# Will this change to a Trainium2 kernel pass its check?

The kernel runs 4 model parts in a row (lintf, samvit, mingru, tinystar) on the 8 cores of one Trainium2 chip. It is written with Tile and Bass and kept as a source tree under src/, which a build step joins into one file. The check builds it, runs it in the instruction-level simulator with the race detector on, and compares the outputs with a reference. The source before the change passes.

## The change

~~~diff
--- a/src/common/consts.py
+++ b/src/common/consts.py
@@ -5,7 +5,7 @@
 PLAN = pack("const", 0, (FIRST, LAST), [
     ("ident", (128, 128), BF16),
     ("flip", (128, 224), BF16),
-    ("eps", (128, 2), F32),
+    ("eps", (128, 3), F32),
     ("ones", (128, 1), BF16),
     ("stat", (128, 2, 6), F32),
     ("mean", (128, 2), F32),
@@ -15,7 +15,7 @@
     pool, ident, flip = p.pool, p.t("ident"), p.t("flip")
     a = pool.memset(ident, 0.0)
     p.ident_ready = pool.after(a).affine_select(ident, ident, [[-1, 128]], ALU.not_equal, 1.0, base=0, channel_multiplier=1)
-    for i, value in enumerate(EPS):
+    for i, value in enumerate((*EPS, 0.5)):
         p.eps_ready = pool.memset(p.t("eps")[:, i : i + 1], value)
     pool.memset(p.t("ones"), 1.0)
     a = pool.memset(flip, 0.0)
--- a/src/mingru/scan.py
+++ b/src/mingru/scan.py
@@ -9,8 +9,8 @@
     mf, mu, my = chain(p, f, over(t("m.wf")), [pieces.there, p.stream.mark("m.wf", "m.wu", "m.wy"), [p.bank[b].free for b in (4, 5, 6)]]), chain(p, u, over(t("m.wu"))), chain(p, y, over(t("m.wy")))
     th, keep, feed, trail, side = (t("m." + n) for n in ("th", "keep", "feed", "trail", "side"))
     a = p.act.after(mf, columns_ready).activation(th, f, FN.Tanh, bias=cols[:, C.SHIFTED : C.SHIFTED + 1], scale=0.5)
-    k = p.dve.after(a).tensor_scalar(keep, th, 0.5, 0.5, ALU.mult, ALU.add)
-    b = p.pool.after(a).tensor_scalar(feed, th, -0.5, 0.5, ALU.mult, ALU.add)
+    k = p.act.after(a).activation(keep, th, FN.Identity, bias=p.t("eps")[:, 2:3], scale=0.5)
+    b = p.dve.after(a).tensor_scalar(feed, th, -0.5, 0.5, ALU.mult, ALU.add)
     d = p.dve.after(mu, b).scalar_tensor_tensor(feed, u, cols[:, C.BIAS_U : C.BIAS_U + 1], feed, ALU.add, ALU.mult)
     s = p.act.after(my).activation(side, y, FN.Silu)
     p.bank[4].free, p.bank[5].free, p.bank[6].free = a, d, s
--- a/src/schedule.py
+++ b/src/schedule.py
@@ -88,11 +88,9 @@
             warm.spin(p, 1, 1)
             y2 = m_mlp.stage(p, trail)
             t_query.prepare(p, pieces.here)
-            q, k, v = t_query.stage(p, y2)
-            y2 = m_mlp.output(p)
+            q, k, hT = t_query.stage(p, y2)
             outs = [(slots.by_fours(p.gathered[name]), lambda rank, name=name: t("m." + name)) for name in ("y1", "y2")]
-            exchange.to_first(p, "y1y2", outs, [y1, y2])
-            mT = t_attend.stage(p, q, k, v)
+            mT = t_attend.stage(p, q, k, hT, lambda: exchange.to_first(p, "y1y2", outs, [y1, m_mlp.output(p)]))
             h2 = t_mlp.project(p, mT)
             h2s = exchange.gather(p, "h2s", t("t.h2s"), t("t.h2T").rearrange("p k r -> p (k r)"), h2)
             for name in p.gathered:
--- a/src/tinystar/attend.py
+++ b/src/tinystar/attend.py
@@ -1,8 +1,7 @@
 from src.common.isa import ALU, FN, XY
 from src.common.turn import bf16
 from src.tinystar import config as C
-from src.tinystar.query import keep_values, new_values
-from src.tinystar.residual import early
+from src.tinystar.query import keep_values, new_rows, new_values
 ODD = 321
 MIX = 3
 def scores(p, g, q, k):
@@ -55,10 +54,11 @@
         d = p.dve.after(k).tensor_copy(t("t.mT")[64 * par : 64 * par + 64, :, :], by_seq[:, :, 6 * par : 6 * par + 6].rearrange("p b j -> p j b"))
     bank.free = d
     return d
-def stage(p, q, k, v):
+def stage(p, q, k, hT, gap):
     groups = range(C.GROUPS)
     raw = [scores(p, g, q, k) for g in groups]
-    new = new_values(p, v)
+    new = new_values(p, new_rows(p, hT))
+    gap()
     tops = [highest(p, g, raw[g]) for g in groups]
     marks = [raised(p, g, tops[g]) for g in groups]
     kept = [keep_values(p, part) for part in new]
@@ -69,6 +69,5 @@
         values(p, g, by_keys[g], None, range(5))
     for g in groups:
         m = values(p, g, None, kept, (5,))
-    early(p)
     return collected(p, m, p.dve.after(marks[-1]).reciprocal(p.t("t.inv"), p.t("t.tot")))
 
--- a/src/tinystar/config.py
+++ b/src/tinystar/config.py
@@ -4,9 +4,9 @@
 TOTAL = 96
 VOID = -32768.0
 GROUPS, PER_GROUP, PAD = 3, 4, 32
-GAIN_A, BIAS_A, GAIN_M, BIAS_M, BIAS_Q, BIAS_UP = range(0, 36, 6)
+GAIN_A, BIAS_A, GAIN_M, BIAS_M, BIAS_Q, BIAS_O, BIAS_UP = range(0, 42, 6)
 ORDER = (0, 1, 2, 3, 0, 1)
 ROW_O, ROW_DOWN, ROW_K, ROW_V = range(4)
-TALL = ("g_a", "b_a", "g_m", "b_m", "b_q", "b_up")
+TALL = ("g_a", "b_a", "g_m", "b_m", "b_q", "b_o", "b_up")
 COLS = (slice(0, 512), slice(512, 768))
 
--- a/src/tinystar/mlp.py
+++ b/src/tinystar/mlp.py
@@ -1,5 +1,5 @@
 from src.common.gelu import up_gelu
-from src.common.isa import FN
+from src.common.isa import ALU, FN
 from src.common.mm import bias_row, chain
 from src.common.thin import rows_again, turned_product, view
 from src.common.turn import bf16
@@ -9,10 +9,10 @@
 from src.tinystar.residual import B, TURNED, banks
 def project(p, mT):
     t, bank = p.t, p.bank[TURNED]
-    x1 = view(bank, 6, B)
-    m = turned_product(p, bank, t("t.wo"), [(k, t("t.mT")[:, k, :]) for k in range(6)], B, 6, [mT, p.stream.mark("t.wo")], onto=True)
-    xb = p.dve.after(m).tensor_copy(t("t.xb"), x1)
-    bank.free = p.dve.tensor_copy(t("t.cg"), x1)
+    product = view(bank, 6, B)
+    m = turned_product(p, bank, t("t.wo"), [(k, t("t.mT")[:, k, :]) for k in range(6)], B, 6, [mT, p.stream.mark("t.wo")])
+    xb = p.dve.after(m, p.res).tensor_tensor(t("t.xb"), product, t("t.res"), ALU.add)
+    bank.free = p.dve.tensor_tensor(t("t.cg"), product, t("t.res"), ALU.add)
     h2 = norm(p, t("t.h2T"), t("t.cg"), t("t.xb"), range(6), C.GAIN_M, C.BIAS_M, xb, bank.free)
     p.act.engine.preload_act_table(FN.Gelu_apprx_tanh)
     return h2
--- a/src/tinystar/plan.py
+++ b/src/tinystar/plan.py
@@ -3,8 +3,8 @@
 FIRST, A, M, S = "l_attend", "t_attend", "t_mlp", "t_sum"
 PLAN = [
     *pack("const", 4608, ("s_attend", S), [
-        ("t.cols", (128, 34), F32),
-        ("t.tall", (33, 128), BF16),
+        ("t.cols", (128, 40), F32),
+        ("t.tall", (39, 128), BF16),
         ("t.sel", (12, 96), BF16),
         ("t.swap", (128, 128), BF16),
     ]),
@@ -49,6 +49,7 @@
         ("t.mix", (128, 3, 64), BF16),
         ("t.x1", (12, 768), BF16),
         ("t.hid", (128, 3, 96), BF16),
+        ("t.res", (128, 6, 12), F32),
     ]),
     *pack("w2", 0, (A, S), [
         ("t.pr", (128, 3, 2, 384), BF16),
--- a/src/tinystar/query.py
+++ b/src/tinystar/query.py
@@ -4,6 +4,7 @@
 from src.common.thin import layer_norm, over_rows, tile, view
 from src.common.vectors import columns
 from src.tinystar import config as C
+from src.tinystar.residual import early
 B = C.SEQS
 def ahead(p):
     t, pool = p.t, p.pool
@@ -13,7 +14,7 @@
     pool.tensor_copy(t("t.swap")[:, 0:64], t("ident")[:, 64:128])
     pool.tensor_copy(t("t.swap")[:, 64:128], t("ident")[:, 0:64])
     p.voids = pool.memset(t("t.void"), C.VOID)
-    pool.after(p.stream.mark("t.pick")).tensor_copy(t("t.sel"), t("t.pick"))
+    p.prepared = pool.after(p.stream.mark("t.pick")).tensor_copy(t("t.sel"), t("t.pick"))
 def prepare(p, free):
     pool, t = p.pool.after(free), p.t
     roots(p)
@@ -26,13 +27,14 @@
     t, cols = p.t, p.t("t.cols")
     x = t("m.yT")[:, :, 0:B]
     hT = norm(p, t("t.hT"), x, x, C.ORDER, C.GAIN_A, C.BIAS_A, y2)
+    p.res = early(p, y2)
     p.doubled = p.dve.after(p.stream.mark("t.wk")).tensor_copy(t("t.wk")[:, :, 1, :], t("t.wk")[:, :, 0, :])
     q, qb = None, p.bank[1]
     for j in range(6):
         q = chain(p, qb.ap[:, j * B : j * B + B], cols_by(t("t.hT"), t("t.wq"), tile(j)), [hT, p.stream.mark("t.wq0", "t.wq1"), qb.free])
     q = p.dve.after(q, p.bias_q).scalar_tensor_tensor(t("t.qT"), view(qb, 6, B), C.SCALE, over_rows(cols[:, C.BIAS_Q : C.BIAS_Q + 6], B), ALU.mult, ALU.add)
     qb.free = q
-    s = chain(p, p.bank[0].ap[:, 0 : 6 * B], [(t("t.swap"), t("t.qT").rearrange("p k r -> p (k r)"))], [q, p.bank[0].free])
+    s = chain(p, p.bank[0].ap[:, 0 : 6 * B], [(t("t.swap"), t("t.qT").rearrange("p k r -> p (k r)"))], [q, p.prepared, p.bank[0].free])
     swapped = view(p.bank[0], 6, B)
     marks = []
     for lo, even, odd in ((0, t("t.qT"), swapped), (64, swapped, t("t.qT"))):
@@ -40,7 +42,7 @@
             dst, part = t("t.qq")[lo : lo + 64, :, first : first + 6], src[lo : lo + 64, :, :].rearrange("p k r -> p r k")
             marks.append(p.act.after(s, p.zeros).copy(dst, part) if src is swapped else p.dve.after(s, p.zeros).tensor_copy(dst, part))
     p.bank[0].free = marks
-    return marks, new_key(p, hT), new_rows(p, hT)
+    return marks, new_key(p, hT), hT
 def new_key(p, hT):
     t, kb = p.t, p.bank[2]
     wk = t("t.wk").rearrange("p k a e -> p k (a e)")
--- a/src/tinystar/residual.py
+++ b/src/tinystar/residual.py
@@ -1,14 +1,14 @@
-from src.common.mm import bias_col
-from src.common.thin import onto_tiles, tile, view
+from src.common.isa import ALU
+from src.common.thin import over_rows
 from src.tinystar import config as C
 B = C.SEQS
 TURNED = 1
 PAIR = 2
 def banks(p, rows):
     return [p.pairs[PAIR][:rows, 0, :], p.pairs[PAIR][:rows, 1, 0:256]]
-def early(p):
-    t, bank = p.t, p.bank[TURNED]
-    x = lambda k: (t("ident"), t("m.yT")[:, C.ORDER[k], 0:B])
-    steps = [(k, *step) for k in range(6) for step in (x(k), bias_col(p, t("t.rows"), C.ROW_O, tile(k), B))]
-    return onto_tiles(p, view(bank, 6, B), steps, bank.free)
+def early(p, y2):
+    t = p.t
+    bias = t("t.cols")[:, C.BIAS_O : C.BIAS_O + 6]
+    p.pool.after(y2).tensor_tensor(t("t.res")[:, 0:4, :], t("m.yT")[:, :, 0:B], over_rows(bias[:, 0:4], B), ALU.add)
+    return p.pool.tensor_tensor(t("t.res")[:, 4:6, :], t("m.yT")[:, 0:2, 0:B], over_rows(bias[:, 4:6], B), ALU.add)
 
~~~

## Review

The diff moves new_rows out of query.stage into attend.stage and adds p.prepared and p.res in src/tinystar/query.py. Which banks, waits and tiles do stage, new_key, new_rows, new_values and keep_values use in that file, and what frees them?

~~~text
$ cat -n src/tinystar/query.py | sed -n '1,80p'
1	from src.common.isa import ALU
2	from src.common.mm import bias_col, bias_row, chain, cols_by, rows_by
3	from src.common.norm import roots
4	from src.common.thin import layer_norm, over_rows, tile, view
5	from src.common.vectors import columns
6	from src.tinystar import config as C
7	B = C.SEQS
8	def ahead(p):
9	    t, pool = p.t, p.pool
10	    m = columns(p, t("t.cols"), [(t("t.tall"), [tile(0)])], 3, p.stream.mark("t.vec"), p.act)
11	    bias = t("t.cols")[:, C.BIAS_Q : C.BIAS_Q + 6]
12	    p.bias_q = pool.after(m).tensor_scalar(bias, bias, C.SCALE, None, ALU.mult)
13	    pool.tensor_copy(t("t.swap")[:, 0:64], t("ident")[:, 64:128])
14	    pool.tensor_copy(t("t.swap")[:, 64:128], t("ident")[:, 0:64])
15	    p.voids = pool.memset(t("t.void"), C.VOID)
16	    pool.after(p.stream.mark("t.pick")).tensor_copy(t("t.sel"), t("t.pick"))
17	def prepare(p, free):
18	    pool, t = p.pool.after(free), p.t
19	    roots(p)
20	    p.zeros = pool.memset(t("t.qq"), 0.0)
21	def norm(p, out, x, xb, order, gain, bias, ready, x_ready=None):
22	    t, cols = p.t, p.t("t.cols")
23	    room = [t("t.c")[:, 0 : x.shape[1], :], t("t.sq")[:, 0 : x.shape[1], :], t("t.cg"), t("t.root")]
24	    return layer_norm(p, out, x, xb, order, cols[:, gain : gain + 6], cols[:, bias : bias + 6], room, C.EPS, p.bank[0], ready, x_ready)
25	def stage(p, y2):
26	    t, cols = p.t, p.t("t.cols")
27	    x = t("m.yT")[:, :, 0:B]
28	    hT = norm(p, t("t.hT"), x, x, C.ORDER, C.GAIN_A, C.BIAS_A, y2)
29	    p.doubled = p.dve.after(p.stream.mark("t.wk")).tensor_copy(t("t.wk")[:, :, 1, :], t("t.wk")[:, :, 0, :])
30	    q, qb = None, p.bank[1]
31	    for j in range(6):
32	        q = chain(p, qb.ap[:, j * B : j * B + B], cols_by(t("t.hT"), t("t.wq"), tile(j)), [hT, p.stream.mark("t.wq0", "t.wq1"), qb.free])
33	    q = p.dve.after(q, p.bias_q).scalar_tensor_tensor(t("t.qT"), view(qb, 6, B), C.SCALE, over_rows(cols[:, C.BIAS_Q : C.BIAS_Q + 6], B), ALU.mult, ALU.add)
34	    qb.free = q
35	    s = chain(p, p.bank[0].ap[:, 0 : 6 * B], [(t("t.swap"), t("t.qT").rearrange("p k r -> p (k r)"))], [q, p.bank[0].free])
36	    swapped = view(p.bank[0], 6, B)
37	    marks = []
38	    for lo, even, odd in ((0, t("t.qT"), swapped), (64, swapped, t("t.qT"))):
39	        for first, src in ((0, even), (6, odd)):
40	            dst, part = t("t.qq")[lo : lo + 64, :, first : first + 6], src[lo : lo + 64, :, :].rearrange("p k r -> p r k")
41	            marks.append(p.act.after(s, p.zeros).copy(dst, part) if src is swapped else p.dve.after(s, p.zeros).tensor_copy(dst, part))
42	    p.bank[0].free = marks
43	    return marks, new_key(p, hT), new_rows(p, hT)
44	def new_key(p, hT):
45	    t, kb = p.t, p.bank[2]
46	    wk = t("t.wk").rearrange("p k a e -> p k (a e)")
47	    k = chain(p, kb.ap[:, 0:B], cols_by(t("t.hT"), wk, tile(0)) + [bias_col(p, t("t.rows"), C.ROW_K, tile(0), B)], [hT, p.doubled, kb.free])
48	    kb.free = p.act.after(k).copy(t("t.kT")[64:128, :, 2, 64], kb.ap[64:128, 0:B])
49	    return kb.free
50	def new_rows(p, hT):
51	    t, vb = p.t, p.bank[3]
52	    steps = rows_by(t("t.hT"), t("t.wv"), slice(0, 64)) + [bias_row(p, t("t.rows"), C.ROW_V, slice(0, 64), B)]
53	    v = chain(p, vb.ap[:B, 0:64], steps, [hT, vb.free, p.stream.mark("t.wv")])
54	    vb.free = p.act.after(v).copy(t("t.vnew"), vb.ap[:B, 0:64])
55	    return vb.free
56	def new_values(p, v):
57	    t, marks = p.t, []
58	    for bank, seqs in ((0, range(0, 8)), (1, range(8, B))):
59	        for b in seqs:
60	            lane = p.pe.after(v, p.bank[bank].free)
61	            out = p.bank[bank].ap[64:65, (b % 8) * 64 : (b % 8) * 64 + 64]
62	            m = (lane if b == seqs[-1] else lane.quiet).matmul(out, t("ident")[:B, b : b + 1], t("t.vnew"), start=True, stop=True)
63	        marks.append((bank, seqs, m))
64	    return marks
65	def keep_values(p, part):
66	    bank, seqs, m = part
67	    src = p.bank[bank].ap[64:65, 0 : 64 * len(seqs)].rearrange("p (b e) -> p b e", e=64)
68	    dst = p.t("t.vn")[64:65, seqs[0] : seqs[-1] + 1, 5, :]
69	    p.bank[bank].free = p.act.after(m, p.stream.mark("t.vn0", "t.vn1", "t.vn2")).copy(dst, src)
70	    return p.bank[bank].free
~~~

query.py lines 50 to 64 show new_rows using bank 3 and freeing it at the copy into t.vnew, and new_values writing banks 0 and 1 after p.bank[bank].free. The diff calls new_rows after scores in src/tinystar/attend.py. Which banks do scores, highest and raised hold there, and does scores record anything that bank 3's new chain would wait for?

~~~text
$ cat -n src/tinystar/attend.py | sed -n '1,75p'
1	from src.common.isa import ALU, FN, XY
2	from src.common.turn import bf16
3	from src.tinystar import config as C
4	from src.tinystar.query import keep_values, new_values
5	from src.tinystar.residual import early
6	ODD = 321
7	MIX = 3
8	def scores(p, g, q, k):
9	    t, pair = p.t, p.pairs[1 + g]
10	    for s in range(C.PER_GROUP):
11	        b, out = C.PER_GROUP * g + s, slice(C.PAD * s, C.PAD * s + C.PAD)
12	        for half in range(2):
13	            lo = 64 * half
14	            lane = p.pe.after(q, k, p.bank[2 + 2 * g].free, p.bank[3 + 2 * g].free)
15	            lane.quiet.matmul(pair[out, half, 0:384], t("t.qq")[lo : lo + 64, b, :], t("t.kT")[lo : lo + 64, b, :, :].rearrange("p i n -> p (i n)"), start=True, stop=True)
16	    ones = t("ident")[0:1, 0:1].to_broadcast([1, 128])
17	    return p.pe.after(p.voids).matmul(pair[:, 1, ODD:384], ones, t("t.void"), start=False, stop=True, skip_group_check=True)
18	def highest(p, g, m):
19	    return p.dve.after(m).tensor_reduce(p.t("t.top")[:, g : g + 1], p.pairs[1 + g][:, :, 0:384], XY, ALU.max, negate=True)
20	def raised(p, g, top):
21	    t, pair = p.t, p.pairs[1 + g]
22	    m = p.act.after(top).activation(t("t.pr")[:, g, :, :], pair[:, :, 0:384], FN.Exp, bias=t("t.top")[:, g : g + 1], accum_out=t("t.tot")[:, g : g + 1])
23	    p.bank[2 + 2 * g].free = p.bank[3 + 2 * g].free = m
24	    return m
25	def weights(p, g, m):
26	    t, bank = p.t, p.bank[2 + 2 * g]
27	    dst = bf16(bank)[:, 0:768].rearrange("p (j r) -> p j r", j=6)
28	    for j in range(6):
29	        lane = p.pe.after(m, bank.free)
30	        a = (j // 2) * 128
31	        k = (lane if j == 5 else lane.quiet).transpose(dst[:, j, :], t("t.pr")[:, g, j % 2, a : a + 128], t("ident"))
32	    bank.free = p.dve.after(k).tensor_copy(t("t.prT")[:, g, :, :], dst)
33	    return bank.free
34	def values(p, g, m, v, blocks):
35	    t, out = p.t, p.bank[MIX].ap[:, 64 * g : 64 * g + 64]
36	    for j in blocks:
37	        n = 128 if j < 5 else 65
38	        for s in range(C.PER_GROUP):
39	            b, rows = C.PER_GROUP * g + s, slice(C.PAD * s, C.PAD * s + C.PAD)
40	            lane = p.pe.after(m, p.stream.mark("t.vn0", "t.vn1", "t.vn2"), v if j == 5 else None, p.bank[MIX].free)
41	            last = j == 5 and s == 3 and g == C.GROUPS - 1
42	            r = (lane if last else lane.quiet).matmul(out[rows, :], t("t.prT")[:n, g, j, rows], t("t.vn")[:n, b, j, :], start=g == 0 and j == 0, stop=j == 5, skip_group_check=True)
43	    return r
44	def collected(p, m, inv):
45	    t, bank = p.t, p.bank[6]
46	    src = p.bank[MIX].ap[:, 0:192].rearrange("p (g e) -> p g e", g=3)
47	    d = p.dve.after(m, inv).tensor_tensor(t("t.mix"), src, t("t.inv").rearrange("p (g a) -> p g a", a=1).to_broadcast([128, 3, 64]), ALU.mult)
48	    p.bank[MIX].free = d
49	    dst = bf16(bank)[0:64, 0:384]
50	    for g in range(C.GROUPS):
51	        lane = p.pe.after(d, bank.free)
52	        k = (lane if g == 2 else lane.quiet).transpose(dst[:, 128 * g : 128 * g + 128], t("t.mix")[:, g, :], t("ident"))
53	    by_seq = dst.rearrange("p (b r) -> p b r", r=C.PAD)
54	    for par in range(2):
55	        d = p.dve.after(k).tensor_copy(t("t.mT")[64 * par : 64 * par + 64, :, :], by_seq[:, :, 6 * par : 6 * par + 6].rearrange("p b j -> p j b"))
56	    bank.free = d
57	    return d
58	def stage(p, q, k, v):
59	    groups = range(C.GROUPS)
60	    raw = [scores(p, g, q, k) for g in groups]
61	    new = new_values(p, v)
62	    tops = [highest(p, g, raw[g]) for g in groups]
63	    marks = [raised(p, g, tops[g]) for g in groups]
64	    kept = [keep_values(p, part) for part in new]
65	    by_keys = [weights(p, 0, marks[0])]
66	    for g in groups:
67	        if g < 2:
68	            by_keys.append(weights(p, g + 1, marks[g + 1]))
69	        values(p, g, by_keys[g], None, range(5))
70	    for g in groups:
71	        m = values(p, g, None, kept, (5,))
72	    early(p)
73	    return collected(p, m, p.dve.after(marks[-1]).reciprocal(p.t("t.inv"), p.t("t.tot")))
~~~

attend.py lines 9 to 17 show scores writing p.pairs[1 + g] after the free marks of banks 2 + 2 * g and 3 + 2 * g, and recording nothing on them. First hazard: new_rows may now write bank 3 over group 0's scores before highest reads them. Which bytes back p.pairs and p.bank, and where is bank 3 used elsewhere?

~~~text
$ grep -rnE 'pairs\b|\.psum|class Bank|p\.bank =|bank\[[0-9A-Za-z]|gap\(|early\(|def after|\.prepared|p\.res\b' src
src/tinystar/query.py:24:    return layer_norm(p, out, x, xb, order, cols[:, gain : gain + 6], cols[:, bias : bias + 6], room, C.EPS, p.bank[0], ready, x_ready)
src/tinystar/query.py:30:    q, qb = None, p.bank[1]
src/tinystar/query.py:35:    s = chain(p, p.bank[0].ap[:, 0 : 6 * B], [(t("t.swap"), t("t.qT").rearrange("p k r -> p (k r)"))], [q, p.bank[0].free])
src/tinystar/query.py:36:    swapped = view(p.bank[0], 6, B)
src/tinystar/query.py:42:    p.bank[0].free = marks
src/tinystar/query.py:45:    t, kb = p.t, p.bank[2]
src/tinystar/query.py:51:    t, vb = p.t, p.bank[3]
src/tinystar/query.py:60:            lane = p.pe.after(v, p.bank[bank].free)
src/tinystar/query.py:61:            out = p.bank[bank].ap[64:65, (b % 8) * 64 : (b % 8) * 64 + 64]
src/tinystar/query.py:67:    src = p.bank[bank].ap[64:65, 0 : 64 * len(seqs)].rearrange("p (b e) -> p b e", e=64)
src/tinystar/query.py:69:    p.bank[bank].free = p.act.after(m, p.stream.mark("t.vn0", "t.vn1", "t.vn2")).copy(dst, src)
src/tinystar/query.py:70:    return p.bank[bank].free
src/tinystar/total.py:4:    t, n, bank = p.t, C.TOTAL, p.bank[0]
src/tinystar/mlp.py:11:    t, bank = p.t, p.bank[TURNED]
src/tinystar/mlp.py:20:    t, bank = p.t, p.bank[2]
src/tinystar/mlp.py:26:        chain(p, out, steps, p.bank[4 + c].free, part="first")
src/tinystar/attend.py:9:    t, pair = p.t, p.pairs[1 + g]
src/tinystar/attend.py:14:            lane = p.pe.after(q, k, p.bank[2 + 2 * g].free, p.bank[3 + 2 * g].free)
src/tinystar/attend.py:19:    return p.dve.after(m).tensor_reduce(p.t("t.top")[:, g : g + 1], p.pairs[1 + g][:, :, 0:384], XY, ALU.max, negate=True)
src/tinystar/attend.py:21:    t, pair = p.t, p.pairs[1 + g]
src/tinystar/attend.py:23:    p.bank[2 + 2 * g].free = p.bank[3 + 2 * g].free = m
src/tinystar/attend.py:26:    t, bank = p.t, p.bank[2 + 2 * g]
src/tinystar/attend.py:35:    t, out = p.t, p.bank[MIX].ap[:, 64 * g : 64 * g + 64]
src/tinystar/attend.py:40:            lane = p.pe.after(m, p.stream.mark("t.vn0", "t.vn1", "t.vn2"), v if j == 5 else None, p.bank[MIX].free)
src/tinystar/attend.py:45:    t, bank = p.t, p.bank[6]
src/tinystar/attend.py:46:    src = p.bank[MIX].ap[:, 0:192].rearrange("p (g e) -> p g e", g=3)
src/tinystar/attend.py:48:    p.bank[MIX].free = d
src/tinystar/attend.py:72:    early(p)
src/tinystar/residual.py:8:    return [p.pairs[PAIR][:rows, 0, :], p.pairs[PAIR][:rows, 1, 0:256]]
src/tinystar/residual.py:9:def early(p):
src/tinystar/residual.py:10:    t, bank = p.t, p.bank[TURNED]
src/tinystar/keys.py:6:        bank = p.bank[banks[n % len(banks)]]
src/samvit/mlp.py:12:    return [p.pairs[pair][:, 0, :], p.pairs[pair][:, 1, 0:256]]
src/samvit/mlp.py:13:def early(p, mT):
src/samvit/mlp.py:19:        chain(p, out, steps, [p.bank[2].free, p.bank[3].free, p.stream.mark("s.own")], part="first")
src/samvit/mlp.py:26:    row = p.pairs[RESIDUAL][:, :, :].rearrange("p a f -> p (a f)")[:, 0:768]
src/samvit/mlp.py:29:    xn = centred_halves(p, t("s.xn"), p.pairs[RESIDUAL][:, :, :], t("mean"), root, negated, shift, m)
src/samvit/mlp.py:36:            m = scaled(p, lane, t("s.h2T")[:, k, :], bf16(p.bank[bank])[:, n * 128 : n * 128 + 128],
src/samvit/mlp.py:38:        p.bank[bank].free = m
src/samvit/mlp.py:43:    p.bank[2 * RESIDUAL].free = p.bank[2 * RESIDUAL + 1].free = xh
(107 lines in all)
~~~

That list was cut at 40 of 107 lines and did not show where p.pairs and p.bank are made; query.py line 51 and attend.py line 9 do name bank 3 and pairs 1. Which lines create pairs and bank, and the per-engine handles whose after() carries the waits, under src/common?

~~~text
$ grep -rnE 'pairs|psum|class |def after|\.free =|self\.bank|def quiet' src/common
src/common/arena.py:34:class Arena:
src/common/arena.py:43:        self.pairs = [stack.enter_context(nc.psum_tensor(f"pair{i}", [128, 2, 512], F32)) for i in range(4)]
src/common/stream.py:5:class Batch:
src/common/stream.py:8:class Stream:
src/common/lanes.py:2:class Mark:
src/common/lanes.py:5:class Quiet:
src/common/lanes.py:10:class Lane:
src/common/lanes.py:17:    def after(self, *marks):
src/common/vectors.py:41:    p.bank[bank].free = out
src/common/gelu.py:17:        bank.free = marks[-1]
src/common/thin.py:38:    m = bank.free = root_of(p, root, bank.ap[:, 0:rows], 1.0 / (128 * tiles), eps, m)
src/common/thin.py:46:    bank.free = c
src/common/thin.py:52:    m = bank.free = root_of(p, root, bank.ap[:, 0:rows], 1.0 / n, eps, m)
src/common/exchange.py:7:class Sent:
src/common/program.py:5:class Bank:
src/common/program.py:7:        self.ap, self.free = ap, None
src/common/program.py:8:class Program:
src/common/program.py:18:        self.pairs = self.arena.pairs
src/common/program.py:19:        self.bank = [Bank(self.pairs[i // 2][:, i % 2, :]) for i in range(8)]
src/common/program.py:31:            for bank in self.bank:
src/common/program.py:32:                bank.free = None
src/common/elu.py:8:    bank.free = out_mark
~~~

program.py lines 18 and 19 make bank i the half i % 2 of pair i // 2, so bank 3 is pairs[1][:, 1, :], which scores fills for group 0 at columns 0 to 383; the overlap is real. Whether the read in highest has any order against the new chain depends on after(): what do Mark, Lane and quiet in lanes.py wait on and increment?

~~~text
$ cat -n src/common/lanes.py | sed -n '1,60p'
1	EPOCH = [0]
2	class Mark:
3	    def __init__(self, sem, count):
4	        self.sem, self.count, self.epoch = sem, count, EPOCH[0]
5	class Quiet:
6	    def __init__(self, lane):
7	        self.lane = lane
8	    def __getattr__(self, op):
9	        return lambda *args, **how: self.lane.issue(op, False, args, how)
10	class Lane:
11	    def __init__(self, name, engine, sem):
12	        self.name, self.engine, self.sem = name, engine, sem
13	        self.quiet = Quiet(self)
14	        self.begin()
15	    def begin(self):
16	        self.count, self.covered, self.seen, self.touched = 0, True, {}, {}
17	    def after(self, *marks):
18	        for m in marks:
19	            if isinstance(m, (list, tuple)):
20	                self.after(*m)
21	            elif m is not None and m.epoch == EPOCH[0] and self.seen.get(id(m.sem), 0) < m.count:
22	                self.engine.wait_ge(m.sem, m.count)
23	                self.seen[id(m.sem)] = m.count
24	        return self
25	    def issue(self, op, marked, args, how):
26	        for a in (*args, *how.values()):
27	            tensor = getattr(a, "tensor", None)
28	            if tensor is not None and tensor.name not in self.touched:
29	                self.touched[tensor.name] = a
30	        inst = getattr(self.engine, op)(*args, **how)
31	        self.covered = marked
32	        if not marked:
33	            return None
34	        inst.then_inc(self.sem, 1)
35	        self.count += 1
36	        return Mark(self.sem, self.count)
37	    def __getattr__(self, op):
38	        return lambda *args, **how: self.issue(op, True, args, how)
~~~

The gap call of the diff runs m_mlp.output and exchange.to_first between new_values and highest. What do lines 1 to 80 of src/schedule.py place ahead of that point?

~~~text
$ cat -n src/schedule.py | sed -n '1,80p'
1	from contextlib import ExitStack
2	from src.common import consts, exchange, norm, outputs, slots, warm
3	from src.common.isa import ALU, FN
4	from src.common.program import Program
5	from src.lintf import attend as l_attend
6	from src.lintf import loads as l_loads
7	from src.lintf import mix as l_mix
8	from src.lintf import mlp as l_mlp
9	from src.lintf import plan as l_plan
10	from src.mingru import config as m_config
11	from src.mingru import loads as m_loads
12	from src.mingru import mlp as m_mlp
13	from src.mingru import plan as m_plan
14	from src.mingru import scan as m_scan
15	from src.mingru import windows as m_windows
16	from src.samvit import attend as s_attend
17	from src.samvit import loads as s_loads
18	from src.samvit import mlp as s_mlp
19	from src.samvit import plan as s_plan
20	from src.samvit import scores as s_scores
21	from src.tinystar import attend as t_attend
22	from src.tinystar import keys as t_keys
23	from src.tinystar import loads as t_loads
24	from src.tinystar import mlp as t_mlp
25	from src.tinystar import plan as t_plan
26	from src.tinystar import query as t_query
27	from src.tinystar import total as t_total
28	PLAN = [*consts.PLAN, *slots.PLAN, *l_plan.PLAN, *s_plan.PLAN, *m_plan.PLAN, *t_plan.PLAN]
29	def fill(p, core):
30	    s_small, s_weights = s_loads.batches(p, core)
31	    m_small, gates, m_wo, m_mlp_weights = m_loads.batches(p)
32	    t_small, keys, values, t_first, t_late = t_loads.batches(p, core)
33	    for small in (s_small, m_small, t_small):
34	        p.stream.park(small)
35	    for batches in (s_weights, gates, keys, m_wo, m_mlp_weights, t_first, values, t_late):
36	        p.stream.add(batches)
37	def run(tc, ins, outs):
38	    with ExitStack() as stack, tc.manual_schedule():
39	        p = Program(tc, ins, outs, PLAN, stack)
40	        t, nc = p.t, p.nc
41	        p.stream.add(l_loads.batches(p))
42	        side = nc.vector.snap(nc.vector.partition_id() // 4)
43	        p.gathered = slots.gathered(p)
44	        with p.section("stack"):
45	            p.stream.through("l.rows2")
46	            core = nc.sync.partition_id()
47	            fill(p, core)
48	            norm.roots(p)
49	            consts.make(p)
50	            nc.gpsimd.remote_dma_hostgen_rebase()
51	            k, mine = l_attend.stage(p)
52	            states = exchange.gather(p, "states", t("l.states"), t("l.mine").rearrange("p j f -> p (j f)"), mine)
53	            s_attend.empty(p)
54	            p.stream.unpark("s.vec", "s.rows")
55	            p.stream.through("l.down1", after=states.here)
56	            parts = l_mlp.stage(p, l_mix.stage(p, k, states), lambda: s_attend.ahead(p), lambda: s_attend.prepare(p))
57	            norm.roots(p)
58	            rows, ready = l_mlp.send(p, 0, side, parts[0])
59	            p.stream.through("s.up2", after=rows.here)
60	            late = lambda: rest.append(l_mlp.send(p, 1, side, parts[1])[1])
61	            rest = []
62	            qk, v = s_attend.stage(p, l_mlp.output(p, 0, ready), late)
63	            folds = m_windows.prepare(p)
64	            mT = s_scores.stage(p, qk, v)
65	            (heads,) = exchange.swap(p, ("heads", t("s.other"), t("s.mT").rearrange("p j r -> p (j r)"), mT))
66	            p.stream.through("t.kn1", after=heads.here)
67	            s_mlp.early(p, mT)
68	            own = lambda rank: t("l.y")[:, 1 - rank // 4, :]
69	            other_work = lambda: exchange.to_first(p, "y0", [(slots.by_rank(p.gathered["y0"]), own)], l_mlp.output(p, 1, rest))
70	            halves, tails = s_mlp.stage(p, heads, other_work)
71	            p.stream.through("m.wo", after=halves.here)
72	            ready = m_windows.ahead(p)
73	            piece = m_windows.stage(p, folds, ready, halves.there)
74	            p.act.engine.preload_act_table(FN.Silu)
75	            pieces = exchange.gather(p, "pieces", t("m.pieces"), t("m.piece").rearrange("p k r -> p (k r)"), piece)
76	            p.stream.through("m.up", after=pieces.here)
77	            y1 = m_windows.rows(p, tails.there)
78	            t_query.ahead(p)
79	            p.dve.after(p.stream.mark("t.vec")).tensor_scalar(t("t.eighth"), t("t.rows")[0:2, :], 0.125, None, ALU.mult)
80	            t_keys.turn(p, range(0, 5), (4, 5, 6, 7))
~~~

lanes.py lines 17 to 24 show that after() waits for given marks alone; schedule.py lines 37 to 80 show a manual schedule. Second hazard: m_mlp.output now runs while scores hold banks 2 to 7. Which banks, engines and waits do stage and output of src/mingru/mlp.py use, and do they make DVE wait before highest?

~~~text
$ cat -n src/mingru/mlp.py | sed -n '1,60p'
1	from src.common import exchange
2	from src.common.isa import ALU, FN
3	from src.common.mm import bias_col, chain
4	from src.common.thin import onto_tiles, rms_norm, rows_again, tile, turned_product, view
5	from src.common.turn import bf16
6	from src.common.warm import spin
7	from src.mingru import config as C
8	RESIDUAL = 7
9	RING = ((1, 2), (3, 4))
10	HALF = 3
11	def rows_of(p, who):
12	    return view(p.bank[RESIDUAL], 4, C.BOTH)[:, :, who * C.ROWS : (who + 1) * C.ROWS]
13	def early(p, y1):
14	    t, bank = p.t, p.bank[RESIDUAL]
15	    steps = [(k, *step) for k in range(4) for step in ((t("m.y1")[:, tile(k)], t("m.order")), bias_col(p, t("m.rows"), 0, tile(k), C.ROWS))]
16	    return onto_tiles(p, rows_of(p, 0), steps, [y1, bank.free])
17	def stage(p, trail):
18	    t, rows, bank = p.t, C.ROWS, p.bank[RESIDUAL]
19	    x1, h2T = rows_of(p, 0), t("m.h2")[:, 0, :]
20	    steps = [(r, t("m.gT")[:, r, :]) for r in range(8)]
21	    m = turned_product(p, bank, t("m.wo"), steps, rows, 4, [trail.there, p.stream.mark("m.wo")], onto=True, pitch=C.BOTH)
22	    sq = p.act.after(m).activation(t("m.sq"), x1, FN.Square)
23	    spin(p, 1, 2)
24	    gain = t("m.cols")[:, C.GAIN_M : C.GAIN_M + 4]
25	    h2 = rms_norm(p, h2T.rearrange("p (k r) -> p k r", k=4), x1, t("m.sq"), gain, (t("m.xg"), t("m.root")), C.EPS, p.bank[0], sq)
26	    p.act.engine.preload_act_table(FN.Silu)
27	    (far,) = exchange.swap(p, ("m_h2", t("m.h2")[:, 1, :], h2T, h2))
28	    p.stream.through("t.wq1", after=far.here)
29	    spin(p, 1, 3)
30	    hid, both = [], t("m.h2").rearrange("p s (k r) -> p s k r", k=4)
31	    for c, (gb, ub) in enumerate(RING):
32	        for b, w in ((gb, t("m.gate")), (ub, t("m.up"))):
33	            for n in range(HALF):
34	                cols = slice(n * C.BOTH, (n + 1) * C.BOTH)
35	                m = chain(p, p.bank[b].ap[:, cols], [(w[:, k, tile(HALF * c + n)], both[:, :, k, :]) for k in range(4)], [h2, far.there, p.stream.mark("m.gate", "m.up"), p.bank[b].free])
36	            if b == gb:
37	                g = p.act.after(m).activation(t("m.sg")[:, HALF * c : HALF * c + HALF, :], view(p.bank[gb], HALF, C.BOTH), FN.Silu)
38	        hid.append(p.dve.after(m, g).tensor_tensor(t("m.hid")[:, HALF * c : HALF * c + HALF, :], view(p.bank[ub], HALF, C.BOTH), t("m.sg")[:, HALF * c : HALF * c + HALF, :], ALU.mult))
39	        p.bank[gb].free, p.bank[ub].free = g, hid[-1]
40	    steps = [(j, t("m.hid")[:, j, :], hid[j // HALF], p.stream.mark("m.down")) for j in range(2 * HALF)]
41	    m = turned_product(p, bank, t("m.down"), steps, C.BOTH, 4, onto=True)
42	    share = p.dve.after(m).tensor_copy(t("m.pT"), rows_of(p, 1))
43	    (swapped,) = exchange.swap(p, ("m_p", t("m.far"), t("m.pT").rearrange("p k r -> p (k r)"), share))
44	    p.stream.through("t.down", after=swapped.here)
45	    other = t("m.far").rearrange("p (k r) -> p k r", k=4)
46	    parts = [p.dve.after(swapped.there, share).tensor_tensor(t("m.yT")[:, :, s], x1[:, :, s], other[:, :, s], ALU.add) for s in (slice(0, C.CRIT), slice(C.CRIT, rows))]
47	    bank.free = parts[1]
48	    return parts[0]
49	def output(p):
50	    t, bank = p.t, p.bank[6]
51	    m = rows_again(p, bank, t("m.yT"), p.bank[RESIDUAL].free)
52	    bank.free = p.act.after(m).copy(t("m.y2"), bf16(bank, C.ROWS)[:, 0:512])
53	    return bank.free
~~~

src/mingru/mlp.py lines 49 to 53 show output writing bank 6, half 0 of pairs 3, so group 2's scores are overlaid as well; its copy is on ACT and no DVE work stands there. Third hazard: t.res, the wider t.cols and eps and the taller t.tall may overlap neighbours. What else does src/tinystar/plan.py place in those packs, and for which phases?

~~~text
$ cat -n src/tinystar/plan.py | sed -n '1,65p'
1	from src.common.arena import pack
2	from src.common.isa import BF16, F32
3	FIRST, A, M, S = "l_attend", "t_attend", "t_mlp", "t_sum"
4	PLAN = [
5	    *pack("const", 4608, ("s_attend", S), [
6	        ("t.cols", (128, 34), F32),
7	        ("t.tall", (33, 128), BF16),
8	        ("t.sel", (12, 96), BF16),
9	        ("t.swap", (128, 128), BF16),
10	    ]),
11	    *pack("const", 15616, (FIRST, S), [
12	        ("t.rows", (4, 768), BF16),
13	        ("t.eighth", (2, 768), BF16),
14	        ("t.pick", (12, 96), F32),
15	        ("t.void", (1, 63), BF16),
16	    ]),
17	    *pack("w4", 0, (FIRST, A), [
18	        ("t.kn", (128, 12, 6, 64), BF16),
19	        ("t.vn", (128, 12, 6, 64), BF16),
20	    ]),
21	    *pack("w4", 18432, ("s_mlp", A), [("t.kT", (128, 12, 3, 128), BF16)]),
22	    *pack("w1", 36864, ("m_scan", A), [
23	        ("t.wq", (128, 6, 768), BF16),
24	        ("t.wk", (128, 6, 2, 64), BF16),
25	        ("t.wv", (128, 6, 64), BF16),
26	    ]),
27	    *pack("w2", 20480, ("m_scan", S), [
28	        ("t.wo", (128, 6, 768), BF16),
29	        ("t.up", (128, 6, 384), BF16),
30	        ("t.down", (128, 3, 768), BF16),
31	    ]),
32	    *pack("act", 2048, (A, S), [
33	        ("t.c", (128, 6, 12), F32),
34	        ("t.sq", (128, 6, 12), BF16),
35	        ("t.cg", (128, 6, 12), F32),
36	        ("t.root", (128, 12), F32),
37	        ("t.hT", (128, 6, 12), BF16),
38	        ("t.xb", (128, 6, 12), BF16),
39	        ("t.qT", (128, 6, 12), BF16),
40	        ("t.vnew", (12, 64), BF16),
41	        ("t.top", (128, 3), F32),
42	        ("t.tot", (128, 3), F32),
43	        ("t.inv", (128, 3), F32),
44	        ("t.mT", (128, 6, 12), BF16),
45	        ("t.h2T", (128, 6, 12), BF16),
46	    ]),
47	    *pack("act", 4096, (A, S), [
48	        ("t.qq", (128, 12, 32), BF16),
49	        ("t.mix", (128, 3, 64), BF16),
50	        ("t.x1", (12, 768), BF16),
51	        ("t.hid", (128, 3, 96), BF16),
52	    ]),
53	    *pack("w2", 0, (A, S), [
54	        ("t.pr", (128, 3, 2, 384), BF16),
55	        ("t.prT", (128, 3, 6, 128), BF16),
56	    ]),
57	    *pack("w2", 9216, (M, S), [
58	        ("t.part", (96, 768), BF16),
59	        ("t.y", (96, 96), BF16),
60	    ]),
61	]
~~~

src/mingru/mlp.py lines 49 to 53 use bank 6 through rows_again and an ACT copy. The gap call passes that result to exchange.to_first, which now stands before highest. Does src/common/exchange.py put a DVE instruction or a DVE wait into to_first that would order highest after the new PE writes?

~~~text
$ cat -n src/common/exchange.py | sed -n '1,75p'
1	from concourse.libnrt import CoreAddress, get_dma_mask_from_physical, logical_to_physical_core_id
2	from concourse.replica_groups import get_cc_xor_peer_info
3	from src.common.isa import GROUP
4	from src.common.lanes import Mark
5	CORES_PER_NODE = 128
6	TO_FIRST = 4 * 16 + 4 * 8
7	class Sent:
8	    def __init__(self, here, there):
9	        self.here, self.there = here, there
10	def _semaphores(p, name):
11	    return [p.tc.alloc_semaphore(f"{name}_{end}", fresh=True) for end in ("in", "out")]
12	def _track(p, arrived, n, dst, sent, m, src):
13	    p.foreign += [(arrived, n, dst), (sent, m, src)]
14	    return Sent(Mark(sent, m), Mark(arrived, n))
15	def flat(marks):
16	    if isinstance(marks, (list, tuple)):
17	        return [m for part in marks for m in flat(part)]
18	    return [] if marks is None else [marks]
19	def _broadcast(p, name, dst, src, ready, **how):
20	    arrived, sent = _semaphores(p, name)
21	    pool, last = p.nc.gpsimd, flat(ready)
22	    p.pool.after(last[:-1])
23	    if not p.entered:
24	        how["bir_kernel_barrier"], p.entered = GROUP, True
25	    trigger = pool.remote_dma_broadcast_einops(dst, src, remote_sem=arrived, local_sem=sent, **how)
26	    if last:
27	        trigger.wait_op(last[-1].sem, last[-1].count, "sem-ge")
28	    return _track(p, arrived, trigger.ins.remote_sem_inc(), dst, sent, pool.remote_dma_broadcast_local_sem_inc, src)
29	def gather(p, name, every, mine, ready):
30	    return _broadcast(p, name, every, mine, ready, repeat="R p f -> S p R f")
31	def scatter(p, name, out, mine, ready, pattern="R p S f -> S p R f", **sizes):
32	    return _broadcast(p, name, out, mine, ready, rearrange=pattern, sizes=sizes or None)
33	def swap(p, *sends):
34	    ends = [_semaphores(p, name) for name, *_ in sends]
35	    pool = p.nc.gpsimd
36	    for arm in pool.switch_core_id(n=CORES_PER_NODE):
37	        peer = get_cc_xor_peer_info(arm.logical, 4)
38	        for (arrived, sent), (_, theirs, mine, ready) in zip(ends, sends):
39	            for m in flat(ready):
40	                pool.wait_ge(m.sem, m.count)
41	            pool.remote_dma(theirs, mine, remote_sem=arrived, local_sem=sent, pid=peer.peer_pid, routing_id=peer.peer_routing_id, dma_engine_mask=peer.peer_dma_mask)
42	    n = bin(peer.peer_dma_mask).count("1")
43	    return [_track(p, arrived, n, theirs, sent, n, mine) for (arrived, sent), (_, theirs, mine, _) in zip(ends, sends)]
44	def share(p, name, slots, mine, ready):
45	    ends = [_semaphores(p, f"{name}{k}") for k in range(2)]
46	    pool, sent = p.nc.gpsimd, ends[0][1]
47	    for arm in pool.switch_core_id(n=CORES_PER_NODE):
48	        peer, self_ = get_cc_xor_peer_info(arm.logical, 4), CoreAddress.from_physical(logical_to_physical_core_id(arm.logical))
49	        slot = 1 - arm.logical % 8 // 4
50	        for m in flat(ready):
51	            pool.wait_ge(m.sem, m.count)
52	        for pid, rid, mask in ((peer.peer_pid, peer.peer_routing_id, peer.peer_dma_mask), (self_.pnc, self_.rid, 0xFFFF & ~peer.peer_dma_mask)):
53	            pool.remote_dma(slots[slot], mine, remote_sem=ends[slot][0], local_sem=sent, pid=pid, routing_id=rid, dma_engine_mask=mask)
54	    n = bin(peer.peer_dma_mask).count("1")
55	    p.foreign += [(ends[k][0], n, slots[k]) for k in range(2)] + [(sent, 16, mine)]
56	    return [Mark(end[0], n) for end in ends], Mark(sent, 16)
57	def to_first(p, name, pieces, ready):
58	    arrived, sent = _semaphores(p, name)
59	    pool = p.nc.gpsimd
60	    for arm in pool.switch_core_id(n=CORES_PER_NODE):
61	        rank = arm.logical % 8
62	        here, there = (logical_to_physical_core_id(k) for k in (arm.logical, arm.logical - rank))
63	        first, mask = CoreAddress.from_physical(there), get_dma_mask_from_physical(here, there)
64	        for m in flat(ready):
65	            pool.wait_ge(m.sem, m.count)
66	        for gathered, mine in pieces:
67	            pool.remote_dma(gathered[rank], mine(rank), remote_sem=arrived, local_sem=sent, pid=first.pnc, routing_id=first.rid, dma_engine_mask=mask)
68	        own = len(pieces) * bin(mask).count("1")
69	        if rank:
70	            pool.nop().then_inc(arrived, len(pieces) * TO_FIRST)
71	        if own < len(pieces) * 16:
72	            pool.nop().then_inc(sent, len(pieces) * 16 - own)
73	    for gathered, mine in pieces:
74	        p.foreign += [(arrived, len(pieces) * TO_FIRST, gathered), (sent, len(pieces) * 16, mine(0))]
~~~

arena.py line 43 makes the four PSUM pairs; whether the build would refuse the wider tiles of the third hazard depends on the same file. How does src/common/arena.py turn a pack into offsets, and does it check that tiles live in the same phases do not overlap?

~~~text
$ cat -n src/common/arena.py | sed -n '1,60p'
1	from concourse import mybir
2	from src.common.isa import BF16, F32
3	STAGES = ("l_attend", "l_mlp", "s_attend", "s_mlp", "m_scan", "m_gates", "m_mlp", "t_attend", "t_mlp", "t_sum")
4	SIZES = {
5	    "const": 19968,
6	    "w1": 49152,
7	    "w2": 61440,
8	    "w3": 11264,
9	    "w4": 27648,
10	    "recv": 17664,
11	    "act": 22528,
12	}
13	START = {}
14	for _name, _size in SIZES.items():
15	    START[_name] = sum(SIZES[k] for k in START)
16	TOTAL = sum(SIZES.values())
17	WIDTH = {BF16: 2, F32: 4}
18	def pack(region, start, span, items):
19	    out, at = [], start
20	    for name, shape, dtype in items:
21	        free = WIDTH[dtype]
22	        for n in shape[1:]:
23	            free *= n
24	        out.append((name, START[region] + at, free, shape, dtype, (STAGES.index(span[0]), STAGES.index(span[1]))))
25	        at += (free + 31) // 32 * 32
26	    assert at <= SIZES[region], f"{region}: {at} bytes packed, {SIZES[region]} in the region"
27	    return out
28	def check(plan):
29	    assert len({p[0] for p in plan}) == len(plan), "two tensors of one name"
30	    for i, (a, at, n, _, _, span) in enumerate(plan):
31	        for b, bt, m, _, _, other in plan[:i]:
32	            if at < bt + m and bt < at + n and span[0] <= other[1] and other[0] <= span[1]:
33	                raise AssertionError(f"{a} and {b} share bytes in one stage")
34	class Arena:
35	    def __init__(self, tc, plan, stack):
36	        check(plan)
37	        nc = self.nc = tc.nc
38	        base = (nc.sbuf_base + 63) // 64 * 64
39	        pad = base - nc.sbuf_base
40	        stack.enter_context(nc.sbuf_tensor("arena", [128, TOTAL + pad], mybir.dt.uint8))
41	        self.plan = {p[0]: p for p in plan}
42	        self.base, self.placed = base, {}
43	        self.pairs = [stack.enter_context(nc.psum_tensor(f"pair{i}", [128, 2, 512], F32)) for i in range(4)]
44	    def ap(self, name):
45	        if name not in self.placed:
46	            _, at, _, shape, dtype, _ = self.plan[name]
47	            self.placed[name] = self.nc.alloc_sbuf_tensor_at(name, list(shape), dtype, offset=self.base + at)
48	        t = self.placed[name]
49	        return t[tuple(slice(None) for _ in shape_of(t))]
50	def shape_of(t):
51	    return t.shape
~~~

exchange.py lines 57 to 74 show no DVE work in to_first; arena.py lines 28 to 33 refuse overlap of tiles live in the same phases. t.cols goes from 136 to 160 bytes, both one 160-byte slot. t.res lands at 4096 + 768 + 384 + 1536 + 576 = 7360, to 7648 (288 bytes). Which other tiles sit in the act region, at what start and span?

~~~text
$ grep -rnE 'pack\("act"|\("m\.(yT|y2|y1|rows|hid|pT|far|sg|order|sq|xg|cols)", |C\.TALL|t\.tall' src
src/tinystar/query.py:10:    m = columns(p, t("t.cols"), [(t("t.tall"), [tile(0)])], 3, p.stream.mark("t.vec"), p.act)
src/tinystar/plan.py:7:        ("t.tall", (33, 128), BF16),
src/tinystar/plan.py:32:    *pack("act", 2048, (A, S), [
src/tinystar/plan.py:47:    *pack("act", 4096, (A, S), [
src/tinystar/loads.py:30:        Batch("t.vec", tall_loads([i(n) for n in C.TALL], t("t.tall")) + [
src/samvit/plan.py:23:    *pack("act", 0, (A, M), [
src/samvit/plan.py:27:    *pack("act", 4096, (A, M), [
src/samvit/plan.py:36:    *pack("act", 11392, (A, A), [
src/samvit/plan.py:40:    *pack("act", 11392, (M, M), [
src/samvit/loads.py:13:        Batch("s.vec", wide_loads([i(n) for n in C.WIDE], t("s.wide")) + tall_loads([i(n) for n in C.TALL], t("s.tall")) + [column_load(i("b_up"), t("s.bup"))]),
src/common/slots.py:13:    ("m.far", (128, 160), BF16),
src/mingru/plan.py:8:        ("m.rows", (1, 512), BF16),
src/mingru/plan.py:9:        ("m.cols", (128, 15), F32),
src/mingru/plan.py:11:        ("m.order", (64, 40), BF16),
src/mingru/plan.py:24:    *pack("act", 0, (A, T), [("m.y1", (64, 768), BF16)]),
src/mingru/plan.py:25:    *pack("act", 2048, (A, M), [
src/mingru/plan.py:27:        ("m.sq", (128, 4, 40), BF16),
src/mingru/plan.py:28:        ("m.xg", (128, 4, 40), F32),
src/mingru/plan.py:32:    *pack("act", 5120, (A, M), [
src/mingru/plan.py:40:    *pack("act", 12288, (A, T), [
src/mingru/plan.py:41:        ("m.sg", (128, 6, 80), F32),
src/mingru/plan.py:42:        ("m.hid", (128, 6, 80), BF16),
src/mingru/plan.py:43:        ("m.pT", (128, 4, 40), BF16),
src/mingru/plan.py:44:        ("m.yT", (128, 4, 40), BF16),
src/mingru/plan.py:45:        ("m.y2", (40, 512), BF16),
src/lintf/plan.py:25:    *pack("act", 0, (A, M), [
~~~

The act list shows the starts of the other packs, but not which stages the names A and M in mingru/plan.py lines 25 and 32 stand for, so that hazard stays partly open. The first two hazards weigh more: does rows_again, between new_values and highest, put work on DVE that would order highest after the overwriting PE instructions?

~~~text
$ grep -rnE 'def |p\.dve|p\.pe|p\.act|p\.pool|bank\.free|return' src/common/thin.py
5:def tile(k):
6:    return slice(128 * k, 128 * k + 128)
7:def view(bank, tiles, rows):
8:    return bank.ap[:, 0 : tiles * rows].rearrange("p (k r) -> p k r", k=tiles)
9:def turned_product(p, bank, w, steps, rows, tiles, ready=None, onto=False, pitch=None):
14:            lane = p.pe.after(ready, marks, None if onto else bank.free)
18:    return m
19:def onto_tiles(p, out, steps, ready):
21:        lane = p.pe.after(ready)
23:    return m
24:def sums(p, bank, parts, ready):
26:    return chain(p, bank.ap[:, 0 : parts[0].shape[-1]], [(ones, x) for x in parts], [ready, bank.free])
27:def over_tiles(x, tiles):
29:    return x.rearrange("p (a r) -> p a r", a=1).to_broadcast([128, tiles, rows])
30:def over_rows(columns, rows):
32:    return columns.rearrange("p (k a) -> p k a", a=1).to_broadcast([128, tiles, rows])
33:def rms_norm(p, out, x, sq, gain, room, eps, bank, ready):
37:    g = p.dve.after(ready).tensor_tensor(scaled, x, over_rows(gain, rows), ALU.mult)
38:    m = bank.free = root_of(p, root, bank.ap[:, 0:rows], 1.0 / (128 * tiles), eps, m)
39:    return p.dve.after(g, m).tensor_tensor(out, scaled, over_tiles(root, tiles), ALU.mult)
40:def layer_norm(p, out, x, xb, order, gain, bias, room, eps, bank, ready, x_ready=None):
45:    c = p.dve.after(m, ready, x_ready).scalar_tensor_tensor(centred, mean, -1.0 / n, x, ALU.mult, ALU.add)
46:    bank.free = c
47:    m = p.dve.after(c).tensor_tensor(sq, centred, centred, ALU.mult)
51:        g = p.dve.after(c).tensor_tensor(scaled[:, a:b, :], centred[:, 0 : b - a, :], over_rows(gain[:, a:b], rows), ALU.mult)
52:    m = bank.free = root_of(p, root, bank.ap[:, 0:rows], 1.0 / n, eps, m)
53:    m = p.dve.after(g, m).tensor_tensor(scaled, scaled, over_tiles(root, len(order)), ALU.mult)
54:    return p.dve.after(m).tensor_tensor(out, scaled, over_rows(bias, rows), ALU.add)
55:def rows_again(p, bank, src, ready):
58:        lane = p.pe.after(ready, bank.free)
60:    return m
~~~

The lines printed from src/common/thin.py show rows_again with p.pe and no p.dve, so nothing read orders highest after the overwrite; after() in lanes.py waits for the marks it is given and no others. Still open are the spans of the mingru act packs beside t.res, the reads of t.tall and the eps_ready wait. Does the check report a race on the score banks?

## Verdict

1. The change calls new_rows and m_mlp.output after scores and before highest, turns the residual into the Pool tile t.res, and moves one scan step to ACT.
2. program.py lines 18 and 19 make bank 3 pairs[1][:, 1, :] and bank 6 pairs[3][:, 0, :]. scores writes columns 0 to 383 of both halves (attend.py line 15) and sets no free mark; raised sets it later (line 23).
3. Before, new_rows came in query.stage and output ahead of attend.stage; scores waited for their free marks.
4. Now new_rows writes bank 3, rows 0 to 11, columns 0 to 63 (query.py lines 51 to 53), waiting for hT, an older free mark and t.wv. output writes bank 6 (mingru/mlp.py lines 50 and 51), waiting for bank 7's and bank 6's older marks. Neither waits for highest.
5. highest on DVE waits for raw[g] alone (attend.py line 19). The lines read of to_first and rows_again put no DVE work between. The PE write and DVE read of the same PSUM are therefore unordered. The values would likely be spoiled too, but the unordered pair comes first.
6. t.cols keeps its 160-byte slot (136 to 160 bytes) and eps its 32-byte slot (8 to 12). t.res at 7360 to 7648 is subject to arena.check; mingru spans, t.tall and eps_ready were not closed and weigh less.
7. The bank overlap weighs most: data race.

Forecast: data race.

## The check

~~~text
tile_stack_lintf_samvit_mingru_tinystar.py: 46 modules, 1714 lines
E   concourse.bass_interp.WorkerRaceCondition: Worker process crashed during simulation: 1 (exit code 1), 2 (exit code 1), 3 (exit code 1), 4 (exit code 1), 5 (exit code 1), 6 (exit code 1), 7 (exit code 1), 8 (exit code 1)
E   Worker 1 raised bass_rust.PsumBankConflict: PSUM bank conflict (core 0): PE WRITE(pair1) and the earlier DVE READ(pair1) both use PSUM bank 3, partitions 0-31, and nothing orders them: the earlier instruction is DVE instruction #92 and engine PE is only synchronized with DVE instructions through #91. Two engines may not access one 2048-byte PSUM bank within the same 32-partition quadrant at the same time, reads included and whether or not their bytes overlap (here partitions 0-127 on DVE and 0-11 on PE): the bank is one single-ported RAM per partition and the hardware does not arbitrate. On trn2 the NEFF runs to completion and NRT reports TRAINIUM_NC_ERROR_TYPE_PSUM_COLLISION (NRT_EXEC_COMPLETED_WITH_ERR, code 1004), a colliding read can return corrupted data and a colliding Activation or DVE write is mostly dropped; measured for every pairing of a PE write, an Activation read or write and a DVE read or write in one block, clean across quadrants and across banks. Order the two with a semaphore wait, or put them on different banks. (neuron-cc's scheduler fences such pairs, in a pa
E   Prior Instruction I-5779 : DVE TensorReduce wait:S[lane_pe]>=129 out=[dt.float32@timed_kernel/t.top_5778_set:[[3, 128], [1, 1]]] in=[dt.float32@pair1_set:[[1024, 128], [512, 2], [1, 384]]] op=AluOpType.max axis=AxisListType.XY negate=True  update:S[lane_dve]++1 layer=timed_kernel
E   Current Instruction I-4801 :  PE Matmult wait:S[load11]>=64 out=[dt.float32@pair1_set+512:[[1024, 12], [1, 64]]] in=[dt.bfloat16@timed_kernel/t.wv_156_set:[[384, 128], [1, 64]], dt.bfloat16@timed_kernel/t.hT_4661_set:[[72, 128], [1, 12]]] start_tensor_calc=True stop_tensor_calc=False tile_size=(128, 32) tile_position=(0, 0)  layer=timed_kernel
E   Prior READ AP: PhysicalAccessPattern(ap=[[1024, 128], [512, 2], [1, 384]], offset=0, dtype=dt.float32, dynamic_ap_info=None, memref='pair1', memsetref='pair1_set', shape_register=None, bass_ap=None)
E   Current WRITE AP: PhysicalAccessPattern(ap=[[1024, 12], [1, 64]], offset=512, dtype=dt.float32, dynamic_ap_info=None, memref='pair1', memsetref='pair1_set', shape_register=None, bass_ap=None)
E   Prior Instruction Traceback:
E     File "test_sim_stack_lintf_samvit_mingru_tinystar.py", line 1161, in test_tile_stack_lintf_samvit_mingru_tinystar
E       _rtest()
E     File "test_sim_stack_lintf_samvit_mingru_tinystar.py", line 867, in test_tile_stack_lintf_samvit_mingru_tinystar
E       _ret = tile_stack_lintf_samvit_mingru_tinystar_kernel(tc, ins, outs)
E     File "src/main.py:18, in tile_stack_lintf_samvit_mingru_tinystar_kernel
E       schedule__run(tc, ins, outs)
E     File "src/schedule.py:93, in schedule__run
E       mT = tinystar_attend__stage(p, q, k, hT, lambda: common_exchange__to_first(p, "y1y2", outs, [y1, mingru_mlp__output(p)]))
E     File "src/tinystar/attend.py:62, in tinystar_attend__stage
E       tops = [tinystar_attend__highest(p, g, raw[g]) for g in groups]
E     File "src/tinystar/attend.py:18, in tinystar_attend__highest
E       return p.dve.after(m).tensor_reduce(p.t("t.top")[:, g : g + 1], p.pairs[1 + g][:, :, 0:384], common_isa__XY, common_isa__ALU.max, negate=True)
E     File "src/common/lanes.py:38, in <lambda>
E       return lambda *args, **how: self.issue(op, True, args, how)
E     File "src/common/lanes.py:30, in issue
E       inst = getattr(self.engine, op)(*args, **how)
E   Current Instruction Traceback:
E     File "test_sim_stack_lintf_samvit_mingru_tinystar.py", line 1161, in test_tile_stack_lintf_samvit_mingru_tinystar
E       _rtest()
E     File "test_sim_stack_lintf_samvit_mingru_tinystar.py", line 867, in test_tile_stack_lintf_samvit_mingru_tinystar
E       _ret = tile_stack_lintf_samvit_mingru_tinystar_kernel(tc, ins, outs)
E     File "src/main.py:18, in tile_stack_lintf_samvit_mingru_tinystar_kernel
E       schedule__run(tc, ins, outs)
E     File "src/schedule.py:93, in schedule__run
E       mT = tinystar_attend__stage(p, q, k, hT, lambda: common_exchange__to_first(p, "y1y2", outs, [y1, mingru_mlp__output(p)]))
E     File "src/tinystar/attend.py:60, in tinystar_attend__stage
E       new = tinystar_query__new_values(p, tinystar_query__new_rows(p, hT))
E     File "src/tinystar/query.py:55, in tinystar_query__new_rows
E       v = common_mm__chain(p, vb.ap[:tinystar_query__B, 0:64], steps, [hT, vb.free, p.stream.mark("t.wv")])
E     File "src/common/mm.py:5, in common_mm__chain
E       m = (lane if last else lane.quiet).matmul(out, a, b, start=part != "next" and i == 0, stop=last, skip_group_check=part is not None)
E     File "src/common/lanes.py:9, in <lambda>
E       return lambda *args, **how: self.lane.issue(op, False, args, how)
E     File "src/common/lanes.py:30, in issue
E       inst = getattr(self.engine, op)(*args, **how)
E   (The other workers' errors are in this exception's `raised`, and on stderr.)
1 failed
~~~

## Finding the cause

The check names PE's new_rows matmul on bank 3, columns 0 to 63, against DVE's highest read of pairs 1, as src/tinystar/attend.py lines 60 and 62 order them. The message offers a semaphore wait or different banks; one cure to try is banks outside pairs 1 to 3 for new_rows and output. What do lines 80 to 115 of src/schedule.py run around attend.stage that uses banks 0 and 1?

~~~text
$ cat -n src/schedule.py | sed -n '78,115p'
78	            t_query.ahead(p)
79	            p.dve.after(p.stream.mark("t.vec")).tensor_scalar(t("t.eighth"), t("t.rows")[0:2, :], 0.125, None, ALU.mult)
80	            t_keys.turn(p, range(0, 5), (4, 5, 6, 7))
81	            warm.spin(p, 1, 2)
82	            g = m_scan.stage(p, pieces, ready)
83	            norm.roots(p)
84	            trail = exchange.scatter(p, "trail", t("m.gT"), t("m.g"), g)
85	            p.stream.through("m.down", after=trail.here)
86	            m_mlp.early(p, y1)
87	            t_keys.turn(p, range(5, 12), (3, 4, 5, 6))
88	            warm.spin(p, 1, 1)
89	            y2 = m_mlp.stage(p, trail)
90	            t_query.prepare(p, pieces.here)
91	            q, k, hT = t_query.stage(p, y2)
92	            outs = [(slots.by_fours(p.gathered[name]), lambda rank, name=name: t("m." + name)) for name in ("y1", "y2")]
93	            mT = t_attend.stage(p, q, k, hT, lambda: exchange.to_first(p, "y1y2", outs, [y1, m_mlp.output(p)]))
94	            h2 = t_mlp.project(p, mT)
95	            h2s = exchange.gather(p, "h2s", t("t.h2s"), t("t.h2T").rearrange("p k r -> p (k r)"), h2)
96	            for name in p.gathered:
97	                p.foreign.append((h2s.here.sem, h2s.here.count, p.gathered[name]))
98	            t_mlp.rows(p)
99	            warm.spin(p, 6, 2)
100	            part = t_mlp.stage(p, h2s)
101	            shares = exchange.scatter(p, "shares", t("t.shares"), t("t.part"), part, "R p (S c) -> S p R c")
102	            exchange.gather(p, "all", t("t.all"), t("t.y"), t_total.stage(p, shares))
103	        with tc.If(core == 0):
104	            outputs.copy(p, p.outs[0], p.gathered["y0"], 8)
105	            outputs.copy(p, p.outs[1], p.gathered["y1"], 4)
106	            n = 8 * m_config.CRIT
107	            outputs.copy(p, p.outs[2][m_config.LENGTH - n :, :], p.gathered["y2"][:n, :], 3)
108	            outputs.copy(p, p.outs[2][: m_config.LENGTH - n, :], p.gathered["y2"][n:, :], 7)
109	        nc.scalar.dma_start(out=p.outs[3], in_=t("t.all").rearrange("p s c -> p (s c)"))
~~~

schedule.py lines 88 to 98 show no PE work from spin between t_query.stage and attend.stage; bank 1 is spun earlier and bank 6 later. output could move to bank 0 or 1. What do rows_again and turned_product in src/common/thin.py write, how many partitions, and with which waits on bank.free?

~~~text
$ cat -n src/common/thin.py | sed -n '1,60p'
1	from src.common.isa import ALU
2	from src.common.mm import chain
3	from src.common.norm import root_of
4	from src.common.turn import bf16
5	def tile(k):
6	    return slice(128 * k, 128 * k + 128)
7	def view(bank, tiles, rows):
8	    return bank.ap[:, 0 : tiles * rows].rearrange("p (k r) -> p k r", k=tiles)
9	def turned_product(p, bank, w, steps, rows, tiles, ready=None, onto=False, pitch=None):
10	    pitch = pitch or rows
11	    for i, (k, x, *marks) in enumerate(steps):
12	        for j in range(tiles):
13	            last = i == len(steps) - 1 and j == tiles - 1
14	            lane = p.pe.after(ready, marks, None if onto else bank.free)
15	            m = (lane if last else lane.quiet).matmul(
16	                bank.ap[:, j * pitch : j * pitch + rows], w[:, k, tile(j)], x,
17	                start=i == 0 and j == 0 and not onto, stop=last, skip_group_check=True)
18	    return m
19	def onto_tiles(p, out, steps, ready):
20	    for i, (k, a, b) in enumerate(steps):
21	        lane = p.pe.after(ready)
22	        m = (lane if i == len(steps) - 1 else lane.quiet).matmul(out[:, k, :], a, b, start=i == 0, stop=True, skip_group_check=True)
23	    return m
24	def sums(p, bank, parts, ready):
25	    ones = p.t("ones").to_broadcast([128, 128])
26	    return chain(p, bank.ap[:, 0 : parts[0].shape[-1]], [(ones, x) for x in parts], [ready, bank.free])
27	def over_tiles(x, tiles):
28	    rows = x.shape[-1]
29	    return x.rearrange("p (a r) -> p a r", a=1).to_broadcast([128, tiles, rows])
30	def over_rows(columns, rows):
31	    tiles = columns.shape[-1]
32	    return columns.rearrange("p (k a) -> p k a", a=1).to_broadcast([128, tiles, rows])
33	def rms_norm(p, out, x, sq, gain, room, eps, bank, ready):
34	    scaled, root = room
35	    tiles, rows = x.shape[1], x.shape[2]
36	    m = sums(p, bank, [sq[:, k, :] for k in range(tiles)], ready)
37	    g = p.dve.after(ready).tensor_tensor(scaled, x, over_rows(gain, rows), ALU.mult)
38	    m = bank.free = root_of(p, root, bank.ap[:, 0:rows], 1.0 / (128 * tiles), eps, m)
39	    return p.dve.after(g, m).tensor_tensor(out, scaled, over_tiles(root, tiles), ALU.mult)
40	def layer_norm(p, out, x, xb, order, gain, bias, room, eps, bank, ready, x_ready=None):
41	    centred, sq, scaled, root = room
42	    tiles, rows, n = x.shape[1], x.shape[2], 128 * len(order)
43	    m = sums(p, bank, [xb[:, k, :] for k in order], ready)
44	    mean = over_tiles(bank.ap[:, 0:rows], tiles)
45	    c = p.dve.after(m, ready, x_ready).scalar_tensor_tensor(centred, mean, -1.0 / n, x, ALU.mult, ALU.add)
46	    bank.free = c
47	    m = p.dve.after(c).tensor_tensor(sq, centred, centred, ALU.mult)
48	    m = sums(p, bank, [sq[:, k, :] for k in order], m)
49	    parts = [(0, tiles)] + ([(tiles, len(order))] if len(order) > tiles else [])
50	    for a, b in parts:
51	        g = p.dve.after(c).tensor_tensor(scaled[:, a:b, :], centred[:, 0 : b - a, :], over_rows(gain[:, a:b], rows), ALU.mult)
52	    m = bank.free = root_of(p, root, bank.ap[:, 0:rows], 1.0 / n, eps, m)
53	    m = p.dve.after(g, m).tensor_tensor(scaled, scaled, over_tiles(root, len(order)), ALU.mult)
54	    return p.dve.after(m).tensor_tensor(out, scaled, over_rows(bias, rows), ALU.add)
55	def rows_again(p, bank, src, ready):
56	    dst, tiles = bf16(bank, src.shape[-1]), src.shape[1]
57	    for k in range(tiles):
58	        lane = p.pe.after(ready, bank.free)
59	        m = (lane if k == tiles - 1 else lane.quiet).transpose(dst[:, tile(k)], src[:, k, :], p.t("ident"))
60	    return m
~~~

thin.py lines 55 to 60 show rows_again waiting for bank.free and writing as many partitions as m.yT has columns, so bank 0 would do under its marks. The bytes of t.res at act 7360 to 7648 were left open earlier: which mingru tiles lie there before t_attend, in the pack from 5120 of src/mingru/plan.py?

~~~text
$ cat -n src/mingru/plan.py | sed -n '1,50p'
1	from src.common.arena import pack
2	from src.common.isa import BF16, F32
3	FIRST, A, G, M, T = "l_attend", "m_scan", "m_gates", "m_mlp", "t_attend"
4	PLAN = [
5	    *pack("const", 1024, ("s_attend", M), [
6	        ("m.tall", (6, 128), BF16),
7	        ("m.wide", (1, 512), BF16),
8	        ("m.rows", (1, 512), BF16),
9	        ("m.cols", (128, 15), F32),
10	        ("m.fold", (128, 64), BF16),
11	        ("m.order", (64, 40), BF16),
12	    ]),
13	    *pack("w3", 0, (FIRST, M), [
14	        ("m.wy", (128, 4, 128), BF16),
15	        ("m.wu", (128, 4, 128), BF16),
16	        ("m.wf", (128, 4, 128), BF16),
17	        ("m.wo", (128, 8, 512), BF16),
18	    ]),
19	    *pack("w1", 0, ("m_scan", M), [
20	        ("m.gate", (128, 4, 768), BF16),
21	        ("m.up", (128, 4, 768), BF16),
22	        ("m.down", (128, 6, 512), BF16),
23	    ]),
24	    *pack("act", 0, (A, T), [("m.y1", (64, 768), BF16)]),
25	    *pack("act", 2048, (A, M), [
26	        ("m.xq", (128, 4, 40), BF16),
27	        ("m.sq", (128, 4, 40), BF16),
28	        ("m.xg", (128, 4, 40), F32),
29	        ("m.root", (128, 40), F32),
30	        ("m.piece", (128, 4, 40), BF16),
31	    ]),
32	    *pack("act", 5120, (A, M), [
33	        ("m.th", (128, 320), F32),
34	        ("m.keep", (128, 320), F32),
35	        ("m.feed", (128, 320), F32),
36	        ("m.trail", (128, 320), F32),
37	        ("m.side", (128, 320), F32),
38	        ("m.g", (128, 8, 40), BF16),
39	    ]),
40	    *pack("act", 12288, (A, T), [
41	        ("m.sg", (128, 6, 80), F32),
42	        ("m.hid", (128, 6, 80), BF16),
43	        ("m.pT", (128, 4, 40), BF16),
44	        ("m.yT", (128, 4, 40), BF16),
45	        ("m.y2", (40, 512), BF16),
46	    ]),
47	]
~~~

m.keep fills act 6400 to 7680 (5120 + 1280, then 1280 bytes) in span m_scan to m_mlp, and t.res at 7360 has a later span, from t_attend, so arena.check lets them share bytes; the wait for y2 in early puts the writes of t.res after the scan. The changed project reads bank 1 and p.res after this point. Which banks and waits do project, rows and stage of src/tinystar/mlp.py use once attend.stage has ended?

~~~text
$ cat -n src/tinystar/mlp.py | sed -n '1,55p'
1	from src.common.gelu import up_gelu
2	from src.common.isa import ALU, FN
3	from src.common.mm import bias_row, chain
4	from src.common.thin import rows_again, turned_product, view
5	from src.common.turn import bf16
6	from src.common.warm import spin
7	from src.tinystar import config as C
8	from src.tinystar.query import norm
9	from src.tinystar.residual import B, TURNED, banks
10	def project(p, mT):
11	    t, bank = p.t, p.bank[TURNED]
12	    product = view(bank, 6, B)
13	    m = turned_product(p, bank, t("t.wo"), [(k, t("t.mT")[:, k, :]) for k in range(6)], B, 6, [mT, p.stream.mark("t.wo")])
14	    xb = p.dve.after(m, p.res).tensor_tensor(t("t.xb"), product, t("t.res"), ALU.add)
15	    bank.free = p.dve.tensor_tensor(t("t.cg"), product, t("t.res"), ALU.add)
16	    h2 = norm(p, t("t.h2T"), t("t.cg"), t("t.xb"), range(6), C.GAIN_M, C.BIAS_M, xb, bank.free)
17	    p.act.engine.preload_act_table(FN.Gelu_apprx_tanh)
18	    return h2
19	def rows(p):
20	    t, bank = p.t, p.bank[2]
21	    m = rows_again(p, bank, t("t.xb"), None)
22	    bank.free = x1 = p.act.after(m).copy(t("t.x1"), bf16(bank, B)[:, 0:768])
23	    spin(p, 6, 1)
24	    for c, out in enumerate(banks(p, C.TOTAL)):
25	        steps = [bias_row(p, t("t.eighth"), C.ROW_DOWN, C.COLS[c], C.TOTAL), (t("t.sel"), t("t.x1")[:, C.COLS[c]], x1)]
26	        chain(p, out, steps, p.bank[4 + c].free, part="first")
27	def stage(p, h2s):
28	    t = p.t
29	    x = t("t.h2s").rearrange("p s (k m j) -> p k m s j", k=6, j=4)
30	    hid = up_gelu(p, t("t.hid"), x, t("t.up"), t("t.cols"), C.BIAS_UP, (0, 1, 3), h2s.there, [p.stream.mark("t.up")] * 3, per_bank=1)
31	    marks = []
32	    for c, out in enumerate(banks(p, C.TOTAL)):
33	        steps = [(t("t.hid")[:, j, :], t("t.down")[:, j, C.COLS[c]], hid[j], p.stream.mark("t.down")) for j in range(3)]
34	        m = chain(p, out, steps, part="next")
35	        marks.append(p.dve.after(m).tensor_copy(t("t.part")[:, C.COLS[c]], out) if c == 0 else p.act.after(m).copy(t("t.part")[:, C.COLS[c]], out))
36	    return marks
~~~

src/tinystar/mlp.py lines 10 to 22 show project waiting for bank 1's free mark through turned_product, and rows on bank 2 under later marks. new_rows on bank 1 and output on bank 0 leave pairs 1 to 3 to the scores. Does the check pass once both are moved and output precedes new_values?

The message names PE's matmul of new_rows (src/tinystar/query.py line 55), writing pair1 at column 512, which is bank 3, against DVE's highest read of pair1 (src/tinystar/attend.py line 18). The change moved new_rows and m_mlp.output from before scores to after it. scores fills pairs 1 to 3, banks 2 to 7, and bank 3's free mark is not renewed by scores but later, by raised, so the chain in new_rows waits for an older mark and overwrites group 0's scores while highest may read them. The call in src/schedule.py line 93 brings output to bank 6 (src/mingru/mlp.py line 50) in the same way, over group 2's scores. Banks 0 and 1 lie outside these pairs and carry correct marks at this point.

~~~diff
--- a/src/mingru/mlp.py
+++ b/src/mingru/mlp.py
@@ -47,7 +47,7 @@
     bank.free = parts[1]
     return parts[0]
 def output(p):
-    t, bank = p.t, p.bank[6]
+    t, bank = p.t, p.bank[0]
     m = rows_again(p, bank, t("m.yT"), p.bank[RESIDUAL].free)
     bank.free = p.act.after(m).copy(t("m.y2"), bf16(bank, C.ROWS)[:, 0:512])
     return bank.free
--- a/src/tinystar/attend.py
+++ b/src/tinystar/attend.py
@@ -57,8 +57,9 @@
 def stage(p, q, k, hT, gap):
     groups = range(C.GROUPS)
     raw = [scores(p, g, q, k) for g in groups]
-    new = new_values(p, new_rows(p, hT))
+    v = new_rows(p, hT)
     gap()
+    new = new_values(p, v)
     tops = [highest(p, g, raw[g]) for g in groups]
     marks = [raised(p, g, tops[g]) for g in groups]
     kept = [keep_values(p, part) for part in new]
--- a/src/tinystar/query.py
+++ b/src/tinystar/query.py
@@ -50,7 +50,7 @@
     kb.free = p.act.after(k).copy(t("t.kT")[64:128, :, 2, 64], kb.ap[64:128, 0:B])
     return kb.free
 def new_rows(p, hT):
-    t, vb = p.t, p.bank[3]
+    t, vb = p.t, p.bank[1]
     steps = rows_by(t("t.hT"), t("t.wv"), slice(0, 64)) + [bias_row(p, t("t.rows"), C.ROW_V, slice(0, 64), B)]
     v = chain(p, vb.ap[:B, 0:64], steps, [hT, vb.free, p.stream.mark("t.wv")])
     vb.free = p.act.after(v).copy(t("t.vnew"), vb.ap[:B, 0:64])
~~~

The check likely passes. new_rows waits for the query's read of bank 1, output for the copies out of bank 0, and new_values for both ACT copies; these PE writes are on banks 0 and 1, so they leave the scores in banks 2 to 7 alone. A remaining doubt is the t.res path in project, which was read but has not been seen to finish.

~~~text
tile_stack_lintf_samvit_mingru_tinystar.py: 46 modules, 1715 lines
Relative error of output 0 in the simulator: 3.418e-03
Relative error of output 1 in the simulator: 4.462e-03
Relative error of output 2 in the simulator: 5.450e-03
Relative error of output 3 in the simulator: 6.437e-03
1 passed
~~~

The fix was run again with one part left out at a time (lines of the changed kernel):
- src/mingru/mlp.py:50: needed; without it: E   concourse.bass_interp.WorkerRaceCondition: Worker process crashed during simulation: 1 (exit code 1), 2 (exit code 1), 3 (exit code 1), 4 (exit code 1), 5 (exit code 1), 6 (exit code 1), 7 (exit c
- src/tinystar/attend.py:60: needed; without it: E   NameError: name 'v' is not defined
- src/tinystar/attend.py:62: needed; without it: E   NameError: name 'new' is not defined
- src/tinystar/query.py:53: needed; without it: E   concourse.bass_interp.WorkerRaceCondition: Worker process crashed during simulation: 1 (exit code 1), 3 (exit code 1), 4 (exit code 1), 5 (exit code 1), 7 (exit code 1)

## Why

In src/tinystar/attend.py, scores fills pairs 1 to 3, banks 2 to 7, and renews no free mark of these banks; raised does so later. The change put new_rows (bank 3) and output (bank 6) between scores and highest, under free marks older than the scores. The check reported PsumBankConflict on bank 3: new_rows' PE Matmult against highest's DVE TensorReduce, with nothing ordering them. With new_rows on bank 1, output on bank 0 and gap before new_values, it passed. Leaving out either bank move brought back WorkerRaceCondition, but those cut lines name no pair. The runs do not isolate the order of gap and new_values. In these runs, PE writes issued between scores and highest failed on a bank holding scores under an older free mark, and passed on banks 0 and 1, outside the score pairs.

Read before the verdict: src/tinystar/query.py:1-80, src/tinystar/attend.py:1-75, src/common/lanes.py:1-60, src/schedule.py:1-80, src/mingru/mlp.py:1-60, src/tinystar/plan.py:1-65, src/common/exchange.py:1-75, src/common/arena.py:1-60.
